# Will this change to a Trainium2 kernel pass its check?

The kernel runs 3 model parts in a row (gpt2xl, stablelm, starcoder3) on the 8 cores of one Trainium2 chip. It is written with Tile and Bass and kept as a source tree under src/, which a build step joins into one file. The check builds it, runs it in the instruction-level simulator with the race detector on, and compares the outputs with a reference. The source before the change passes.

## The change

~~~diff
--- a/src/common/down.py
+++ b/src/common/down.py
@@ -2,7 +2,7 @@
 from src.common.context import BF16, F32
 def new_part(cx, width):
     cx.parts += 1
-    return cx.arena.tile("part", [128, width], BF16, cx.parts % 3)
+    return cx.arena.tile("part", [128, width], BF16, cx.parts % 2)
 def partial_rows(cx, part, hid, kt, weights, width, cut):
     for lo in range(0, width, cut):
         acc = cx.arena.bank("acc", [128, cut], F32)
--- a/src/common/stream.py
+++ b/src/common/stream.py
@@ -5,10 +5,11 @@
     def __init__(self, cx):
         self.cx, self.loads = cx, 0
         self.ring = [cx.tc.alloc_semaphore(f"stream{i}") for i in range(RING)]
-    def load(self, tile, pieces, queues=("sync",), after=None):
+    def load(self, tile, pieces, queues=("sync",), after=None, short=False):
         sem = self.ring[self.loads % RING]
         self.loads += 1
-        pieces = [p for piece in pieces for p in short_runs(*piece)]
+        if short:
+            pieces = [p for piece in pieces for p in short_runs(*piece)]
         with self.cx.tc.tile_critical(name=f"load{self.loads}", done={(sem, 16 * len(pieces)): [tile]}):
             if after is not None:
                 self.cx.nc.sync.keepalive_nop([self.cx.nc.sync.lower_ap(after)])
@@ -39,7 +40,7 @@
             pieces = []
             for index, src in sources:
                 pieces += tiled(t[(slice(None), slice(None), *index)], src[128 * lo : min(rows, 128 * hi)], min(rows, 128 * hi) - 128 * lo)
-            cx.stream.load(t, pieces, after=after)
+            cx.stream.load(t, pieces, after=after, short=True)
             self.tiles.append(t)
             self.parts += [t[:, k] for k in range(hi - lo)]
     def __getitem__(self, k):
--- a/src/gpt2xl/config.py
+++ b/src/gpt2xl/config.py
@@ -5,6 +5,7 @@
 LAST_HEAD = 24 * HEAD
 FF_OWN, FF_LOCAL = 768, 256
 TILES = TOKENS // 128
+STEPS = ((0, 1), (2, 3), (4, 5))
 CHUNKS = {"A": (0, 1), "B": (2, 3, 4, 5)}
 EPS = 1e-5
 KT = ktiles(D)
--- a/src/gpt2xl/ln1.py
+++ b/src/gpt2xl/ln1.py
@@ -1,7 +1,6 @@
 from src.common import evac, mm, norms
 from src.common.context import BF16, F32
-from src.gpt2xl.config import CHUNKS, D, EPS, KT, OWN, PIECES, ROW_CHUNKS, TILES, span
-SECOND = (2, 3, 4, 5, "own")
+from src.gpt2xl.config import D, EPS, KT, OWN, PIECES, ROW_CHUNKS, TILES
 def load(cx, st, tiles, queues=("sync",)):
     x = cx.ins["gpt2xl_x"]
     for j in tiles:
@@ -9,7 +8,7 @@
             t = st.x[j] = cx.arena.tile("xo", [96, D], BF16)
             cx.stream.load(t, [(t[OWN * i : OWN * i + OWN], x[cx.own(128 * i, OWN, OWN), :]) for i in range(TILES)], queues)
         else:
-            t = st.x[j] = cx.arena.tile("x", [128, D], BF16, j % 4)
+            t = st.x[j] = cx.arena.tile("x", [128, D], BF16, j)
             cx.stream.load(t, [(t, x[128 * j : 128 * j + 128, :])], queues)
 def start(cx, st):
     st.hT = cx.arena.tile("hT", [128, 13, 768], BF16)
@@ -23,14 +22,14 @@
         n = st.n[j] = cx.arena.tile("no" if j == "own" else "n", list(st.x[j].shape), BF16, 0 if j == "own" else j % 4)
         norms.normalize(cx, n, st.x[j], stats[i], act=i % 2 == 1)
         yield
-def columns(cx, st, name, ring):
+def columns(cx, st, js, ring):
     gain, bias = (lambda k: cx.vec("g_a", k)), (lambda k: cx.vec("b_a", k))
-    if name == "own":
+    if js == "own":
         yield from norms.rows_to_columns(cx, st.hTo, [(st.n["own"], 0)], PIECES, gain, bias, ring)
     else:
-        first, count = span(name)
-        tiles = [(st.n[j], 128 * j - first) for j in CHUNKS[name]]
-        yield from norms.rows_to_columns(cx, st.hT[:, :, first : first + count], tiles, PIECES, gain, bias, ring)
+        first = 128 * js[0]
+        tiles = [(st.n[j], 128 * j - first) for j in js]
+        yield from norms.rows_to_columns(cx, st.hT[:, :, first : first + 128 * len(js)], tiles, PIECES, gain, bias, ring)
 def residual(cx, st):
     st.xbT = cx.arena.tile("xbT", [128, 13, 96], F32)
     for g in (0, 7):
--- a/src/gpt2xl/mlp_down.py
+++ b/src/gpt2xl/mlp_down.py
@@ -17,7 +17,7 @@
     down.sum_in_columns(cx, y, local, boxes, [cx.consts.stack16] * len(js), KT)
     split_rows(lambda a, b, c: nc.vector.tensor_tensor(a, b, c, ALU.add), st.y0T[:, :, own], y, st.xd[:, :, own])
     yield
-    rows = st.rows[name] = cx.arena.tile("y0r", [n, D], BF16, 0 if name == "A" else 1 + js[0] // 2 % 2)
+    rows = st.rows[name] = cx.arena.tile("y0r" if name == "A" else "y0rB", [n, D], BF16, 0 if name == "A" else js[0] // 2 - 1)
     down.columns_to_rows(cx, rows, st.y0T[:, :, own], KT)
     for i, j in enumerate(js):
         box = st.y0[j]
--- a/src/gpt2xl/plan.py
+++ b/src/gpt2xl/plan.py
@@ -5,7 +5,7 @@
 from src.gpt2xl.config import CHUNKS, D, FF_LOCAL, FF_OWN, LAST_HEAD, QKV, own_span, span
 LN2_PHASES = {"A": ("attn", "attn"), "B": ("ob", "mlpA")}
 REGIONS = [
-    Region("x", 3200, "ln1", "qkv", 4), Region("n", 3200, "ln1", "qkv", 4), Region("xo", 3200, "ln1", "qkv"), Region("no", 3200, "ln1", "qkv"),
+    Region("x", 3200, "ln1", "qkv", 6), Region("n", 3200, "ln1", "qkv", 4), Region("xo", 3200, "ln1", "qkv"), Region("no", 3200, "ln1", "qkv"),
     Region("hT", 19968, "ln1", "qkv"), Region("hTo", 2496, "ln1", "qkv"), Region("xbT", 4992, "ln1", "ob"),
     Region("w3", 14976, "ln1", "qkv"), Region("w2", 3328, "ln1", "qkv"), Region("w24", 4992, "ln1", "qkv"), Region("wo", 41600, "ln1", "ob"),
     Region("wup", 19968, "ln1", "mlpB"), Region("wupL", 6656, "ln1", "mlpA"),
@@ -18,15 +18,15 @@
     Region("mask24", 1536, "qkv", "attn"), Region("keys24", 3072, "ln1", "qkv"), Region("tok24", 4, "ln1", "qkv"),
     Region("mixT", 2496, "ln1", "ob"), Region("h2o", 2496, "attn", "mlpA"),
     Region("hidA", 3072, "mlpA", "mlpA"), Region("hidB", 6144, "mlpB", "l3c"), Region("hidL", 384, "attn", "l3c"),
-    Region("part", 4096, "mlpA", "l3c", 3), Region("xd", 4992, "attn", "l3c"),
-    Region("y0T", 2496, "mlpA", "l3c"), Region("y0r", 3200, "mlpA", "l3c", 3),
+    Region("part", 4096, "mlpA", "l3c", 2), Region("xd", 4992, "attn", "l3c"),
+    Region("y0T", 2496, "mlpA", "l3c"), Region("y0r", 3200, "mlpA", "l3c"), Region("y0rB", 3200, "l3b", "l3c", 2),
     Region("bv", 384, "ln1", "qkv"), Region("bkv", 256, "ln1", "qkv"),
     *(Region("ln2" + c + s, n * own_span(c)[1] * 13, *LN2_PHASES[c]) for c in CHUNKS for s, n in (("_x", 4), ("_t", 4), ("_sq", 2))),
     *(Region("ln2" + c + s, 4 * own_span(c)[1], *LN2_PHASES[c]) for c in CHUNKS for s in ("_mean", "_rstd", "_bits")),
 ]
 BOXES = {"kv24": ([96, 8, 128], "ln1", "attn"), "mix": ([128, 8, QKV], "ln1", "ob"), "h2A": ([128, 8, 13, 32], "ln1", "mlpA")}
 MIDDLE_BOXES = {"h2B": ([128, 8, 13, 64], "ob", "mlpB"), **{f"part{j}": ([128, D], "ob", "mlpA") for j in (0, 1)},
-                **{f"y0_{j}": ([128, D], "ob", "l3c") for j in (0, 1)}}
+                "y0_0": ([128, D], "ob", "l3a"), "y0_1": ([128, D], "ob", "l2n")}
 LATE_BOXES = {f"part{j}": ([128, D], "l3a", "l3c") for j in range(2, 6)}
 PUSHES, MIDDLE_PUSHES, LATE_PUSHES = 1 + 6 + 1, 1 + 2 + 2, 8
 def early_vectors(cx):
--- a/src/gpt2xl/qkv.py
+++ b/src/gpt2xl/qkv.py
@@ -1,6 +1,6 @@
 from src.common import evac, mm
 from src.common.context import ALU, BF16, F32
-from src.gpt2xl.config import CHUNKS, KP, QKV, span
+from src.gpt2xl.config import KP, QKV
 def start(cx, st):
     nc = cx.nc
     st.q01, st.q2, *st.k = (cx.arena.tile("qk", [128, 768], BF16, i) for i in range(5))
@@ -15,8 +15,8 @@
     yield
 def scaled(cx, out, in_, bias):
     cx.nc.vector.tensor_scalar(out, in_, bias, 0.125, ALU.add, ALU.mult)
-def chunk(cx, st, name):
-    first, count = span(name)
+def chunk(cx, st, js):
+    first, count = 128 * js[0], 128 * len(js)
     cols, w, v = slice(first, first + count), st.w3, cx.vec
     lhs = {"q01": lambda k: w[k][:, 0, 0:128], "k01": lambda k: w[k][:, 1, 0:128], "q2": lambda k: st.w2[:, k, :]}
     for m, at in lhs.items():
@@ -31,7 +31,7 @@
             scaled(cx, st.q2[0:64, cols], acc[0:64], v("q2")[0:64])
             evac.shift(cx, st.k[2][0:64, cols], acc[64:128], v("q2")[64:128], act=True)
         yield
-    for j in CHUNKS[name]:
+    for j in js:
         acc = cx.arena.bank("acc", [128, QKV], F32)
         mm.accumulate(cx, acc, [(st.hT[:, k, 128 * j : 128 * j + 128], w[k][:, 2, :]) for k, _ in KP])
         cx.nc.vector.tensor_tensor(st.v[:, j, :], acc, st.bv, ALU.add)
--- a/src/schedule.py
+++ b/src/schedule.py
@@ -7,11 +7,11 @@
 from src.common.stream import Stream
 from src.common.weave import by_hand, chain, run as run_stages, weave
 from src.gpt2xl import attention, head24, ln1, ln2, mlp_down, mlp_up, oproj, plan, qkv
-from src.gpt2xl.config import D
+from src.gpt2xl.config import D, STEPS
 from src.stablelm import down as down2, gate_up, norm as norm2, output as output2, plan as plan2
 from src.stablelm.config import D as D2
 from src.starcoder3 import cache, mix, norm as norm3, oproj as oproj3, plan as plan3, qkv as qkv3, scores
-PHASES = ["ln1", "qkv", "attn", "ob", "mlpA", "mlpB", "l2a", "l2b", "l3a", "l3b", "l3c"]
+PHASES = ["ln1", "qkv", "attn", "ob", "mlpA", "mlpB", "l2n", "l2a", "l2b", "l3a", "l3b", "l3c"]
 RINGS = {"acc": [(0, 1), (1, 1)], "tr": [(2, 1)], "mix": [(3, 1)], "wide": [(4, 2), (6, 2)], "half": [(4, 1), (6, 1)],
          "quad": [(4, 1), (5, 1), (6, 1), (7, 1)], "triple": [(4, 3)], "pair": [(0, 2)]}
 BOXES2 = plan2.BOXES | plan3.EARLY_BOXES
@@ -32,13 +32,18 @@
         layers(cx)
 def layers(cx):
     nc = cx.nc
-    st, st2, st3 = SimpleNamespace(x={}, x2={}, hid={}, sums={}, mix={}, rows={}), SimpleNamespace(wgu=[]), SimpleNamespace()
+    st, st2, st3 = SimpleNamespace(x={}, x2={}, hid={}, sums={}, mix={}, rows={}), SimpleNamespace(wgu=[], parts=[]), SimpleNamespace()
     ln1.load(cx, st, (0, 1))
     cx.consts, cx.vec = Consts(cx), Vectors()
     vectors = [cx.vec.load(cx, "vec0", plan.early_vectors(cx), "scalar")]
     plan.small_loads(cx, st)
     plan.qkv_loads(cx, st)
-    ln1.load(cx, st, (2, 3))
+    ln1.load(cx, st, (2, 3, 4, 5))
+    ln1.load(cx, st, ("own",), ("scalar",))
+    vectors += [cx.vec.load(cx, f"vec{i + 1}", v(cx), "scalar") for i, v in enumerate((plan.late_vectors, plan2.vectors, plan3.vectors))]
+    plan.last_head_loads(cx, st)
+    plan.o_loads(cx, st)
+    plan.up_loads(cx, st)
     ln1.start(cx, st)
     cx.ex = Exchange(cx)
     cx.ex.open(tiles(cx, plan.BOXES), plan.PUSHES)
@@ -46,25 +51,7 @@
     oproj.start(cx, st)
     head24.start(cx, st)
     with by_hand(cx):
-        run_stages(ln1.statistics(cx, st, (0, 1), 0))
-        cx.vec.turn(cx, vectors[0])
-        ln1.load(cx, st, (4, 5, "own"))
-        plan.last_head_loads(cx, st)
-        vectors += [cx.vec.load(cx, f"vec{i + 1}", v(cx), "sync") for i, v in enumerate((plan.late_vectors, plan2.vectors, plan3.vectors))]
-        plan.o_loads(cx, st)
-        plan.up_loads(cx, st)
-        run_stages(ln1.columns(cx, st, "A", "quad"), qkv.third_head(cx, st))
-        second = ln1.statistics(cx, st, ln1.SECOND, 2)
-        weave(qkv.chunk(cx, st, "A"), second)
-        weave(chain(ln1.columns(cx, st, "B", "acc"), ln1.columns(cx, st, "own", "acc")), attention.tiles(cx, st, (0, 1)))
-        weave(qkv.chunk(cx, st, "B"), chain(head24.project(cx, st), ln1.residual(cx, st)))
-        for v in vectors[1:]:
-            cx.vec.turn(cx, v)
-        plan.down_loads(cx, st)
-        ln2.start(cx, st)
-        mlp_up.start(cx, st)
-        weave(attention.tiles(cx, st, (2, 3, 4, 5)), chain(head24.attend(cx, st), oproj.chunk(cx, st, "A"), ln2.chunk(cx, st, "A")))
-        run_stages(mlp_up.local(cx, st, "A"))
+        first_half(cx, st, st2, st3, vectors)
         gathered = nc.dram_tensor("y0_gathered", [4, 128, D], BF16)
         gathered1 = nc.dram_tensor("y1_gathered", [2, 128, D2], BF16)
         cx.ex.open(tiles(cx, plan.MIDDLE_BOXES), plan.MIDDLE_PUSHES)
@@ -77,22 +64,45 @@
         weave(mlp_up.chunk(cx, st, "B"), mlp_down.finish(cx, st, "A", (0, 1)))
         plan2.gate_up_loads(cx, st2, (2, 3), after=st.y0[1])
         plan2.down_loads(cx, st2)
-        plan3.qkv_loads(cx, st3)
+        plan3.query_loads(cx, st3)
         cx.ex.open(tiles(cx, BOXES2), plan2.PUSHES + plan3.EARLY_PUSHES)
         run_stages(norm2.run(cx, st2, st.y0), gate_up.run(cx, st2))
-        plan3.value_loads(cx, st3)
+        plan3.key_loads(cx, st3)
         qkv3.rotation(cx, st3)
         cache.start(cx, st3)
         run_stages(down2.run(cx, st2, ("spec16", "spec8")))
-        run_stages(cache.run(cx, st3))
+        plan3.value_loads(cx, st3, after=cx.ex.boxes["spec8"])
         plan3.o_loads(cx, st3)
         cx.ex.open(tiles(cx, BOXES3) | {"y0_rest": gathered[:], "y1_gathered": gathered1[:]}, plan.LATE_PUSHES + plan2.LATE_PUSHES + plan3.PUSHES)
-        weave(chain(norm3.run(cx, st3, st.y0[0]), qkv3.run(cx, st3)), mlp_down.tile(cx, st, "B", 2))
-        weave(chain(norm3.residual(cx, st3), scores.queries(cx, st3), scores.new_keys(cx, st3), scores.run(cx, st3)), mlp_down.tile(cx, st, "B", 3))
-        weave(mix.run(cx, st3), chain(mlp_down.finish(cx, st, "B", (2, 3)), mlp_down.tile(cx, st, "B", 4)))
-        weave(chain(mix.columns(cx, st3), oproj3.run(cx, st3)), chain(mlp_down.tile(cx, st, "B", 5), output2.run(cx, st2, st.rows["A"])))
-        run_stages(mlp_down.finish(cx, st, "B", (4, 5)))
+        third_layer(cx, st, st2, st3)
     cx.ex.close()
+def first_half(cx, st, st2, st3, vectors):
+    a, b, c = STEPS
+    run_stages(ln1.statistics(cx, st, a, 0))
+    cx.vec.turn(cx, vectors[0])
+    run_stages(ln1.columns(cx, st, a, "quad"), qkv.third_head(cx, st))
+    weave(qkv.chunk(cx, st, a), ln1.statistics(cx, st, b, 2))
+    run_stages(ln1.columns(cx, st, b, "acc"))
+    weave(qkv.chunk(cx, st, b), (attention.tiles(cx, st, a), 2), ln1.statistics(cx, st, c, 4))
+    run_stages(ln1.columns(cx, st, c, "acc"))
+    weave(qkv.chunk(cx, st, c), (attention.tiles(cx, st, b), 2), ln1.statistics(cx, st, ("own",), 6))
+    plan.down_loads(cx, st)
+    plan3.key_value_loads(cx, st3)
+    for v in vectors[1:]:
+        cx.vec.turn(cx, v)
+    ln2.start(cx, st)
+    mlp_up.start(cx, st)
+    head = chain(ln1.columns(cx, st, "own", "acc"), head24.project(cx, st), ln1.residual(cx, st), head24.attend(cx, st))
+    weave(attention.tiles(cx, st, c), (chain(head, oproj.chunk(cx, st, "A"), ln2.chunk(cx, st, "A")), 2))
+    run_stages(mlp_up.local(cx, st, "A"))
+def third_layer(cx, st, st2, st3):
+    weave(norm3.run(cx, st3, st.y0[0]), cache.run(cx, st3))
+    weave(qkv3.run(cx, st3), mlp_down.tile(cx, st, "B", 2))
+    weave(chain(norm3.residual(cx, st3), scores.queries(cx, st3), scores.new_keys(cx, st3), scores.run(cx, st3)),
+          chain(output2.run(cx, st2, st.rows["A"]), mlp_down.tile(cx, st, "B", 3)))
+    weave(mix.run(cx, st3), chain(mlp_down.finish(cx, st, "B", (2, 3)), mlp_down.tile(cx, st, "B", 4)))
+    weave(chain(mix.columns(cx, st3), oproj3.run(cx, st3)), mlp_down.tile(cx, st, "B", 5))
+    run_stages(mlp_down.finish(cx, st, "B", (4, 5)))
 def tiles(cx, boxes):
     return {n: cx.arena.tile("box_" + n, s, BF16) for n, (s, _, _) in boxes.items()}
 def shape_bytes(shape):
--- a/src/stablelm/config.py
+++ b/src/stablelm/config.py
@@ -11,4 +11,6 @@
     if m < 12:
         return [(128 * m, 128, 0)]
     return [(1536, 64, 0), (0, 64, 64)] if m == 12 else [(128 * m - Y0, 128, 0)]
+GATE, TAIL, UP = 0, FF_OWN, FF_OWN + 64
+WIDTH = UP + FF_OWN
 
--- a/src/stablelm/gate_up.py
+++ b/src/stablelm/gate_up.py
@@ -1,17 +1,19 @@
 from src.common import mm
 from src.common.context import ACT, ALU, BF16, F32
-from src.stablelm.config import FF_OWN, TOKENS
+from src.stablelm.config import FF_OWN, GATE, TAIL, TOKENS, UP
 def run(cx, st):
     nc = cx.nc
     st.hid = cx.arena.tile("hid2", [128, 6, 256], BF16)
     nc.gpsimd.memset(st.hid[:, :, TOKENS:], 0.0)
+    for t in st.parts:
+        nc.vector.tensor_copy(t[:, :, TAIL : TAIL + 64], t[:, :, UP + FF_OWN - 64 :])
     project = lambda out, col: mm.accumulate(cx, out, [(st.wgu[k][:, col : col + 128], st.hT[:, k, :]) for k in range(16)])
     for m in range(6):
         both = m < 5
         acc = cx.arena.bank("acc", [128, 2, TOKENS], F32)
-        project(acc[:, 0], 128 * m)
+        project(acc[:, 0], GATE + 128 * m)
         if both:
-            project(acc[:, 1], FF_OWN + 64 + 128 * m)
+            project(acc[:, 1], UP + 128 * m)
         rows = slice(0, 128 if both else 64)
         up = acc[:, 1] if both else acc[64:128, 0]
         act = cx.arena.tile("silu", [128, TOKENS], F32, m % 2)
--- a/src/stablelm/plan.py
+++ b/src/stablelm/plan.py
@@ -1,33 +1,31 @@
 from src.common.arena import Region
 from src.common.context import BF16
 from src.common.stream import Weights, tiled
-from src.stablelm.config import D, FF_OWN, Y0
+from src.stablelm.config import D, FF_OWN, GATE, UP, WIDTH, Y0
 EIGHT = ("core_a", "core_b", "hbm")
 SHARDS = {"stablelm_w_gate": (None, EIGHT), "stablelm_w_up": (None, EIGHT), "stablelm_w_down": (EIGHT, None)}
 REGIONS = [
-    Region("wgu", 16 * 1408 * 2, "mlpA", "l2a"), Region("wdn2", 6 * D * 2, "mlpA", "l2b"),
-    Region("n2", 3200, "l2a", "l2a", 2), Region("h2T", 16 * 192 * 2, "l2a", "l2a"),
+    Region("wgu", 16 * WIDTH * 2, "mlpA", "l2a"), Region("wdn2", 6 * D * 2, "mlpA", "l2b"),
+    Region("n2", 3200, "l2n", "l2n", 2), Region("h2T", 16 * 192 * 2, "l2n", "l2a"),
     Region("silu", 768, "l2a", "l2a", 2), Region("hid2", 6 * 256 * 2, "l2a", "l2b"),
-    Region("y1T", 1024, "l3c", "l3c"), Region("y1r", 4096, "l3c", "l3c"),
+    Region("y1T", 1024, "l3b", "l3c"), Region("y1r", 4096, "l3b", "l3c"),
 ]
-BOXES = {"d2_0": ([128, D], "l2a", "l3c"), "d2_1": ([128, D], "l2a", "l3c")}
+BOXES = {"d2_0": ([128, D], "l2n", "l3c"), "d2_1": ([128, D], "l2n", "l3c")}
 PUSHES, LATE_PUSHES = 2, 2
 def vectors(cx):
     return [(n + "2", [(0, 0, v[:Y0]), (25, 0, v[Y0 + 384 :]), (26, 0, v[Y0 : Y0 + 384])]) for n in "gb" for v in [cx.ins[f"stablelm_{n}_m"]]]
 def gate_up_loads(cx, st, parts, after=None):
-    ins, half, row_bytes = cx.ins, FF_OWN, 2 * 2 * FF_OWN
-    columns = [("w_gate", 0, half, 0), ("w_up", half - 64, half, half), ("w_up", 0, half - 64, half + 64)]
     for lo, hi in ((4 * p, 4 * p + 4) for p in parts):
-        t = cx.arena.tile("wgu", [128, hi - lo, 2 * half], BF16, at=lo * row_bytes)
+        t = cx.arena.tile("wgu", [128, hi - lo, WIDTH], BF16, at=lo * WIDTH * 2)
         pieces = []
-        for name, a, b, at in columns:
-            w, out = ins["stablelm_" + name], slice(at, at + b - a)
+        for name, at in (("w_gate", GATE), ("w_up", UP)):
+            w, out = cx.ins["stablelm_" + name], slice(at, at + FF_OWN)
             if lo < 12:
-                pieces += tiled(t[:, :, out], w[128 * lo : 128 * hi, a:b], 128 * (hi - lo))
+                pieces += tiled(t[:, :, out], w[128 * lo : 128 * hi], 128 * (hi - lo))
             else:
-                pieces += [(t[0:64, 0, out], w[1536:Y0, a:b]), (t[64:128, 0, out], w[Y0 + 384 :, a:b])]
-                pieces += tiled(t[:, 1:4, out], w[Y0 : Y0 + 384, a:b], 384)
-        cx.stream.load(t, pieces, after=after)
+                pieces += [(t[0:64, 0, out], w[1536:Y0]), (t[64:128, 0, out], w[Y0 + 384 :])] + tiled(t[:, 1:4, out], w[Y0 : Y0 + 384], 384)
+        cx.stream.load(t, pieces, after=after, short=True)
+        st.parts.append(t)
         st.wgu += [t[:, k] for k in range(hi - lo)]
 def down_loads(cx, st):
     st.wdn = Weights(cx, "wdn2", [D], [((), cx.ins["stablelm_w_down"][:, :])], FF_OWN, (3,), pad=False)
--- a/src/starcoder3/cache.py
+++ b/src/starcoder3/cache.py
@@ -1,13 +1,11 @@
 from src.common import evac, mm
 from src.common.context import BF16
-from src.starcoder3.plan import cache_pieces
-from src.starcoder3.config import BLOCKS, HEAD, KEYS, PAIRS, PAST
+from src.starcoder3.config import BLOCKS, KEYS, PAIRS, PAST
 def start(cx, st):
     st.kT = cx.arena.tile("kT3", [128, PAIRS, KEYS], BF16)
 def run(cx, st):
     for i in range(PAIRS):
-        k = cx.arena.tile("kn", [128, BLOCKS, HEAD], BF16, i % 2)
-        cx.stream.load(k, cache_pieces(k, cx.ins["starcoder3_k_past"], i))
+        k = st.kn[i]
         turned = cx.arena.bank("wide", [128, BLOCKS, 128], BF16)
         for b in range(BLOCKS):
             mm.transpose(cx, turned[:, b, :], k[:, b, :])
--- a/src/starcoder3/plan.py
+++ b/src/starcoder3/plan.py
@@ -7,9 +7,9 @@
     "w_q": (None, EIGHT), "b_q": (EIGHT,), "w_k": (None, EIGHT), "b_k": (EIGHT,), "w_v": (None, EIGHT), "b_v": (EIGHT,),
     "k_past": (EIGHT, None, None, None), "v_past": (EIGHT, None, None, None), "w_o": (None, EIGHT), "b_o": (EIGHT,)}.items()}
 REGIONS = [
-    Region("wq3", 24 * OWN_COLS * 2, "l2a", "l3a"), Region("wkv3", 24 * 64 * 2, "l2a", "l3a"), Region("wo3", 24 * OWN_COLS * 2, "l3a", "l3c"),
-    Region("kn", BLOCKS * 128 * 2, "l2b", "l2b", 2), Region("kT3", PAIRS * KEYS * 2, "l2b", "l3b"), Region("v3", BLOCKS * 128 * 2, "l2b", "l3c", PAIRS),
-    Region("rot", 256, "l2b", "l3b"), Region("sgn", 4, "l2b", "l2b"), Region("bo3", OWN_COLS * 2, "l2b", "l3b"),
+    Region("wq3", 24 * OWN_COLS * 2, "l2a", "l3a"), Region("wkv3", 24 * 64 * 2, "attn", "l3a"), Region("wo3", 24 * OWN_COLS * 2, "l3a", "l3c"),
+    Region("kn", BLOCKS * 128 * 2, "l2b", "l3a", 6), Region("kT3", PAIRS * KEYS * 2, "l2b", "l3b"), Region("v3", BLOCKS * 128 * 2, "l2b", "l3c", PAIRS),
+    Region("rot", 256, "l2b", "l3b"), Region("sgn", 4, "l2b", "l3a"), Region("bo3", OWN_COLS * 2, "l2b", "l3b"),
     Region("x3T", 768, "l3a", "l3b"), Region("h3T", 1152, "l3a", "l3a"), Region("x3r", D * 2, "l3b", "l3b"), Region("x3o", OWN_COLS * 4, "l3b", "l3c"),
     *(Region("ln3" + n, size, "l3a", "l3a") for n, size in (("_c", 1536), ("_sq", 768), ("_t", 1536), ("_mean", 96), ("_rstd", 96), ("_bits", 96))),
     Region("q3T", 3 * TOKENS * 2, "l3a", "l3a"), Region("kv3T", TOKENS * 2, "l3a", "l3a"), Region("q3r", 448 * 2, "l3a", "l3b"),
@@ -17,7 +17,7 @@
     Region("p3", KEYS * 2, "l3b", "l3c", 2), Region("pt3", BLOCKS * 128 * 2, "l3c", "l3c", 2), Region("ptl", 256, "l3c", "l3c", 2),
     Region("mix3", 144, "l3c", "l3c"), Region("mix3r", OWN_COLS * 2, "l3c", "l3c"), Region("m3T", 24 * TOKENS * 2, "l3c", "l3c"), Region("y2o", OWN_COLS * 2, "l3c", "l3c"),
 ]
-EARLY_BOXES = {"spec16": ([128, Y1], "l2a", "l3a"), "spec8": ([64, Y1], "l2a", "l3a")}
+EARLY_BOXES = {"spec16": ([128, Y1], "l2n", "l3a"), "spec8": ([64, Y1], "l2n", "l3a")}
 BOXES = {"q3": ([24, OWN_COLS], "l3a", "l3b"), "kv3": ([1, 3, 2, 8, 32], "l3a", "l3c"), "m3": ([24, 8, OWN_COLS], "l3a", "l3c"),
          "y2": ([24, 8, OWN_COLS], "l3a", "l3c")}
 EARLY_PUSHES, PUSHES = 2, 2 + 1 + 1
@@ -25,17 +25,22 @@
     v = {k[11:]: a for k, a in cx.ins.items() if k.startswith("starcoder3_")}
     return [("g3", [(0, 0, v["g_a"])]), ("b3", [(0, 0, v["b_a"])]), ("bq3", [(0, 0, v["b_q"])]), ("bkv3", [(0, 0, v["b_k"]), (0, 32, v["b_v"])]),
             *((n, [(0, 0, v[n][0]), (1, 0, v[n][0])]) for n in ("cos", "sin"))]
-def qkv_loads(cx, st):
+def query_loads(cx, st):
+    st.wq = Weights(cx, "wq3", [OWN_COLS], [((), cx.ins["starcoder3_w_q"][:, :])], D, (12,))
+def key_value_loads(cx, st):
     ins = cx.ins
-    st.wq = Weights(cx, "wq3", [OWN_COLS], [((), ins["starcoder3_w_q"][:, :])], D, (12,))
     st.wkv = Weights(cx, "wkv3", [2, 32], [((i,), ins["starcoder3_" + n][:, :]) for i, n in enumerate(("w_k", "w_v"))], D)
 def cache_pieces(dst, cache, i):
     src = cache[i // 2, i % 2].rearrange("(p b) e -> p b e", b=BLOCKS)
     return [(dst[:, a:b], src[:, a:b]) for a, b in ((0, 4), (4, 8), (8, 11))]
-def value_loads(cx, st):
+def key_loads(cx, st):
+    st.kn = [cx.arena.tile("kn", [128, BLOCKS, HEAD], BF16, i) for i in range(PAIRS)]
+    for i, k in enumerate(st.kn):
+        cx.stream.load(k, cache_pieces(k, cx.ins["starcoder3_k_past"], i))
+def value_loads(cx, st, after):
     st.v = [cx.arena.tile("v3", [128, BLOCKS, HEAD], BF16, i) for i in range(PAIRS)]
     for i in range(PAIRS):
-        cx.stream.load(st.v[i], cache_pieces(st.v[i], cx.ins["starcoder3_v_past"], i))
+        cx.stream.load(st.v[i], cache_pieces(st.v[i], cx.ins["starcoder3_v_past"], i), after=after if i == 0 else None)
     st.bo = cx.arena.tile("bo3", [TOKENS, OWN_COLS], BF16)
     cx.stream.load(st.bo, [(st.bo, cx.ins["starcoder3_b_o"][:].partition_broadcast(TOKENS))])
 def o_loads(cx, st):
~~~

## Review

The change moves loads, splits PHASES, alters rings of tiles (part, x, y0r, kn) and makes short_runs optional. First question: how does the present src/schedule.py order phases, loads and exchanges?

~~~text
$ cat -n src/schedule.py | sed -n '1,80p'
1	from contextlib import ExitStack
2	from types import SimpleNamespace
3	from src.common.arena import Arena, Region
4	from src.common.consts import Consts, Vectors
5	from src.common.context import BF16, Context
6	from src.common.exchange import Exchange
7	from src.common.stream import Stream
8	from src.common.weave import by_hand, chain, run as run_stages, weave
9	from src.gpt2xl import attention, head24, ln1, ln2, mlp_down, mlp_up, oproj, plan, qkv
10	from src.gpt2xl.config import D
11	from src.stablelm import down as down2, gate_up, norm as norm2, output as output2, plan as plan2
12	from src.stablelm.config import D as D2
13	from src.starcoder3 import cache, mix, norm as norm3, oproj as oproj3, plan as plan3, qkv as qkv3, scores
14	PHASES = ["ln1", "qkv", "attn", "ob", "mlpA", "mlpB", "l2a", "l2b", "l3a", "l3b", "l3c"]
15	RINGS = {"acc": [(0, 1), (1, 1)], "tr": [(2, 1)], "mix": [(3, 1)], "wide": [(4, 2), (6, 2)], "half": [(4, 1), (6, 1)],
16	         "quad": [(4, 1), (5, 1), (6, 1), (7, 1)], "triple": [(4, 3)], "pair": [(0, 2)]}
17	BOXES2 = plan2.BOXES | plan3.EARLY_BOXES
18	BOXES3 = plan.LATE_BOXES | plan3.BOXES
19	ALL_BOXES = plan.BOXES | plan.MIDDLE_BOXES | BOXES2 | BOXES3
20	COMMON = [
21	    Region("ones", 256, "ln1", "l3c"), Region("ident", 256, "ln1", "l3c"), Region("causal", 256, "ln1", "attn"),
22	    Region("stack16", 32, "ln1", "l3c"), Region("stack8", 32, "ln1", "l3c"), *(Region(f"vec{i}", 256, "ln1", "l3c") for i in range(4)), *(Region(f"vec{i}_rows", 128, "ln1", "qkv") for i in range(4)),
23	    Region("ln_stats", 120, "ln1", "l2a", 7), *(Region("ln_" + n, 64, "ln1", "l2a", 7) for n in ("mv", "rstd", "bits", "var", "low")),
24	]
25	def run(tc, ins, outs):
26	    cx = Context(tc, ins, outs)
27	    cx.core, cx.parts, cx.lows = tc.nc.partition_id(), 0, 0
28	    with ExitStack() as stack:
29	        boxes = [Region("box_" + n, shape_bytes(s), a, b) for n, (s, a, b) in ALL_BOXES.items()]
30	        cx.arena = Arena(tc, stack, COMMON + plan.REGIONS + plan2.REGIONS + plan3.REGIONS + boxes, PHASES, RINGS)
31	        cx.stream = Stream(cx)
32	        layers(cx)
33	def layers(cx):
34	    nc = cx.nc
35	    st, st2, st3 = SimpleNamespace(x={}, x2={}, hid={}, sums={}, mix={}, rows={}), SimpleNamespace(wgu=[]), SimpleNamespace()
36	    ln1.load(cx, st, (0, 1))
37	    cx.consts, cx.vec = Consts(cx), Vectors()
38	    vectors = [cx.vec.load(cx, "vec0", plan.early_vectors(cx), "scalar")]
39	    plan.small_loads(cx, st)
40	    plan.qkv_loads(cx, st)
41	    ln1.load(cx, st, (2, 3))
42	    ln1.start(cx, st)
43	    cx.ex = Exchange(cx)
44	    cx.ex.open(tiles(cx, plan.BOXES), plan.PUSHES)
45	    qkv.start(cx, st)
46	    oproj.start(cx, st)
47	    head24.start(cx, st)
48	    with by_hand(cx):
49	        run_stages(ln1.statistics(cx, st, (0, 1), 0))
50	        cx.vec.turn(cx, vectors[0])
51	        ln1.load(cx, st, (4, 5, "own"))
52	        plan.last_head_loads(cx, st)
53	        vectors += [cx.vec.load(cx, f"vec{i + 1}", v(cx), "sync") for i, v in enumerate((plan.late_vectors, plan2.vectors, plan3.vectors))]
54	        plan.o_loads(cx, st)
55	        plan.up_loads(cx, st)
56	        run_stages(ln1.columns(cx, st, "A", "quad"), qkv.third_head(cx, st))
57	        second = ln1.statistics(cx, st, ln1.SECOND, 2)
58	        weave(qkv.chunk(cx, st, "A"), second)
59	        weave(chain(ln1.columns(cx, st, "B", "acc"), ln1.columns(cx, st, "own", "acc")), attention.tiles(cx, st, (0, 1)))
60	        weave(qkv.chunk(cx, st, "B"), chain(head24.project(cx, st), ln1.residual(cx, st)))
61	        for v in vectors[1:]:
62	            cx.vec.turn(cx, v)
63	        plan.down_loads(cx, st)
64	        ln2.start(cx, st)
65	        mlp_up.start(cx, st)
66	        weave(attention.tiles(cx, st, (2, 3, 4, 5)), chain(head24.attend(cx, st), oproj.chunk(cx, st, "A"), ln2.chunk(cx, st, "A")))
67	        run_stages(mlp_up.local(cx, st, "A"))
68	        gathered = nc.dram_tensor("y0_gathered", [4, 128, D], BF16)
69	        gathered1 = nc.dram_tensor("y1_gathered", [2, 128, D2], BF16)
70	        cx.ex.open(tiles(cx, plan.MIDDLE_BOXES), plan.MIDDLE_PUSHES)
71	        st.y0 = {j: cx.ex.boxes[f"y0_{j}"] if j < 2 else gathered[j - 2] for j in range(6)}
72	        run_stages(oproj.chunk(cx, st, "B"))
73	        plan2.gate_up_loads(cx, st2, (0, 1))
74	        weave(mlp_up.chunk(cx, st, "A"), (ln2.chunk(cx, st, "B"), 2))
75	        st.y0T = cx.arena.tile("y0T", [128, 13, 96], BF16)
76	        run_stages(mlp_down.tile(cx, st, "A", 0), mlp_down.tile(cx, st, "A", 1), mlp_up.local(cx, st, "B"))
77	        weave(mlp_up.chunk(cx, st, "B"), mlp_down.finish(cx, st, "A", (0, 1)))
78	        plan2.gate_up_loads(cx, st2, (2, 3), after=st.y0[1])
79	        plan2.down_loads(cx, st2)
80	        plan3.qkv_loads(cx, st3)
~~~

The question now: how does src/common/arena.py place regions over the phases?

~~~text
$ cat -n src/common/arena.py | sed -n '1,80p'
1	import random
2	from dataclasses import dataclass
3	PARTITION_BYTES = 212_480
4	BANK_BYTES = 2048
5	@dataclass(frozen=True)
6	class Region:
7	    name: str
8	    bytes: int
9	    first: str
10	    last: str
11	    slots: int = 1
12	    @property
13	    def span(self):
14	        return -(-self.bytes // 32) * 32 * self.slots
15	def place(regions, live, rank):
16	    placed, offsets, top = [], {}, 0
17	    for r in sorted(regions, key=rank):
18	        a, b = live[r.name]
19	        at = 0
20	        for lo, hi, first, last in placed:
21	            if first <= b and a <= last and lo < at + r.span:
22	                at = max(at, hi)
23	        offsets[r.name] = at
24	        top = max(top, at + r.span)
25	        placed.append((at, at + r.span, a, b))
26	        placed.sort()
27	    return offsets, top
28	def fit(regions, phases, tries=400):
29	    live = {r.name: (phases.index(r.first), phases.index(r.last)) for r in regions}
30	    best = None
31	    for seed in range(tries):
32	        shake = random.Random(seed)
33	        weight = {r.name: r.span * (1 + (seed > 0) * shake.uniform(-0.6, 0.6)) for r in regions}
34	        offsets, top = place(regions, live, lambda r: (-weight[r.name], r.name))
35	        if best is None or top < best[1]:
36	            best = offsets, top
37	        if top <= PARTITION_BYTES:
38	            return best
39	    raise AssertionError(f"SBUF plan needs {best[1]} bytes per partition")
40	class Arena:
41	    def __init__(self, tc, stack, regions, phases, rings):
42	        self.regions = {r.name: r for r in regions}
43	        self.offsets, self.top = fit(regions, phases)
44	        self.sbuf = stack.enter_context(tc.sbuf_pool(name="arena", bufs=1))
45	        self.psum = stack.enter_context(tc.psum_pool(name="banks", bufs=1))
46	        self.rings, self.turn, self.made = rings, dict.fromkeys(rings, 0), 0
47	    def tile(self, name, shape, dtype, slot=0, at=0):
48	        r = self.regions[name]
49	        size = dtype_bytes(dtype)
50	        for n in shape[1:]:
51	            size *= n
52	        assert at + size <= r.bytes and slot < r.slots, (name, shape, at + size, r.bytes)
53	        self.made += 1
54	        where = self.offsets[name] + slot * (r.span // r.slots) + at
55	        return self.sbuf.tile(list(shape), dtype, offset=where, name=f"{name}_{self.made}", tag=f"{name}_{self.made}")
56	    def bank(self, ring, shape, dtype):
57	        runs = self.rings[ring]
58	        first, count = runs[self.turn[ring] % len(runs)]
59	        self.turn[ring] += 1
60	        size = dtype_bytes(dtype)
61	        for n in shape[1:]:
62	            size *= n
63	        assert size <= count * BANK_BYTES, (ring, shape)
64	        self.made += 1
65	        return self.psum.tile(list(shape), dtype, offset=first * BANK_BYTES, name=f"{ring}_{self.made}", tag=f"{ring}_{self.made}")
66	def dtype_bytes(dtype):
67	    return 4 if "32" in str(dtype) else 2
~~~

Which phase-crossing order do the lines from 80 on of src/schedule.py give to the third layer?

~~~text
$ cat -n src/schedule.py | sed -n '80,110p'
80	        plan3.qkv_loads(cx, st3)
81	        cx.ex.open(tiles(cx, BOXES2), plan2.PUSHES + plan3.EARLY_PUSHES)
82	        run_stages(norm2.run(cx, st2, st.y0), gate_up.run(cx, st2))
83	        plan3.value_loads(cx, st3)
84	        qkv3.rotation(cx, st3)
85	        cache.start(cx, st3)
86	        run_stages(down2.run(cx, st2, ("spec16", "spec8")))
87	        run_stages(cache.run(cx, st3))
88	        plan3.o_loads(cx, st3)
89	        cx.ex.open(tiles(cx, BOXES3) | {"y0_rest": gathered[:], "y1_gathered": gathered1[:]}, plan.LATE_PUSHES + plan2.LATE_PUSHES + plan3.PUSHES)
90	        weave(chain(norm3.run(cx, st3, st.y0[0]), qkv3.run(cx, st3)), mlp_down.tile(cx, st, "B", 2))
91	        weave(chain(norm3.residual(cx, st3), scores.queries(cx, st3), scores.new_keys(cx, st3), scores.run(cx, st3)), mlp_down.tile(cx, st, "B", 3))
92	        weave(mix.run(cx, st3), chain(mlp_down.finish(cx, st, "B", (2, 3)), mlp_down.tile(cx, st, "B", 4)))
93	        weave(chain(mix.columns(cx, st3), oproj3.run(cx, st3)), chain(mlp_down.tile(cx, st, "B", 5), output2.run(cx, st2, st.rows["A"])))
94	        run_stages(mlp_down.finish(cx, st, "B", (4, 5)))
95	    cx.ex.close()
96	def tiles(cx, boxes):
97	    return {n: cx.arena.tile("box_" + n, s, BF16) for n, (s, _, _) in boxes.items()}
98	def shape_bytes(shape):
99	    size = 2
100	    for n in shape[1:]:
101	        size *= n
102	    return size
~~~

What regions and load functions does src/gpt2xl/plan.py hold, and which phases does each box claim?

~~~text
$ cat -n src/gpt2xl/plan.py | sed -n '1,80p'
1	import numpy as np
2	from src.common.arena import Region
3	from src.common.context import BF16, F32
4	from src.common.stream import Weights
5	from src.gpt2xl.config import CHUNKS, D, FF_LOCAL, FF_OWN, LAST_HEAD, QKV, own_span, span
6	LN2_PHASES = {"A": ("attn", "attn"), "B": ("ob", "mlpA")}
7	REGIONS = [
8	    Region("x", 3200, "ln1", "qkv", 4), Region("n", 3200, "ln1", "qkv", 4), Region("xo", 3200, "ln1", "qkv"), Region("no", 3200, "ln1", "qkv"),
9	    Region("hT", 19968, "ln1", "qkv"), Region("hTo", 2496, "ln1", "qkv"), Region("xbT", 4992, "ln1", "ob"),
10	    Region("w3", 14976, "ln1", "qkv"), Region("w2", 3328, "ln1", "qkv"), Region("w24", 4992, "ln1", "qkv"), Region("wo", 41600, "ln1", "ob"),
11	    Region("wup", 19968, "ln1", "mlpB"), Region("wupL", 6656, "ln1", "mlpA"),
12	    Region("wdn", 19200, "attn", "l3c"), Region("wdnL", 6400, "attn", "l3c"),
13	    Region("qk", 1536, "ln1", "attn", 5), Region("v", 2304, "ln1", "attn"),
14	    Region("p", 1536, "qkv", "attn", 3), Region("pt", 1536, "qkv", "attn", 3), Region("mixr", 384, "qkv", "attn", 2),
15	    Region("small", 32, "ln1", "l3c", 9),
16	    Region("p24", 1536, "attn", "attn"), Region("pt24", 1536, "attn", "attn"),
17	    Region("kvr", 256, "qkv", "attn"), Region("q24", 192, "ln1", "attn"), Region("k24", 1536, "ln1", "attn"),
18	    Region("mask24", 1536, "qkv", "attn"), Region("keys24", 3072, "ln1", "qkv"), Region("tok24", 4, "ln1", "qkv"),
19	    Region("mixT", 2496, "ln1", "ob"), Region("h2o", 2496, "attn", "mlpA"),
20	    Region("hidA", 3072, "mlpA", "mlpA"), Region("hidB", 6144, "mlpB", "l3c"), Region("hidL", 384, "attn", "l3c"),
21	    Region("part", 4096, "mlpA", "l3c", 3), Region("xd", 4992, "attn", "l3c"),
22	    Region("y0T", 2496, "mlpA", "l3c"), Region("y0r", 3200, "mlpA", "l3c", 3),
23	    Region("bv", 384, "ln1", "qkv"), Region("bkv", 256, "ln1", "qkv"),
24	    *(Region("ln2" + c + s, n * own_span(c)[1] * 13, *LN2_PHASES[c]) for c in CHUNKS for s, n in (("_x", 4), ("_t", 4), ("_sq", 2))),
25	    *(Region("ln2" + c + s, 4 * own_span(c)[1], *LN2_PHASES[c]) for c in CHUNKS for s in ("_mean", "_rstd", "_bits")),
26	]
27	BOXES = {"kv24": ([96, 8, 128], "ln1", "attn"), "mix": ([128, 8, QKV], "ln1", "ob"), "h2A": ([128, 8, 13, 32], "ln1", "mlpA")}
28	MIDDLE_BOXES = {"h2B": ([128, 8, 13, 64], "ob", "mlpB"), **{f"part{j}": ([128, D], "ob", "mlpA") for j in (0, 1)},
29	                **{f"y0_{j}": ([128, D], "ob", "l3c") for j in (0, 1)}}
30	LATE_BOXES = {f"part{j}": ([128, D], "l3a", "l3c") for j in range(2, 6)}
31	PUSHES, MIDDLE_PUSHES, LATE_PUSHES = 1 + 6 + 1, 1 + 2 + 2, 8
32	def early_vectors(cx):
33	    v = {k[7:]: a for k, a in cx.ins.items() if k.startswith("gpt2xl_")}
34	    q, k = v["b_q"], v["b_k"]
35	    return [("g_a", [(0, 0, v["g_a"])]), ("b_a", [(0, 0, v["b_a"])]), ("q01", [(0, 0, q[cx.own(0, QKV, 128)])]), ("k01", [(0, 0, k[cx.own(0, QKV, 128)])]),
36	            ("q2", [(0, 0, q[cx.own(128, QKV, 64)]), (1, 0, k[cx.own(128, QKV, 64)])]), ("q24", [(0, 0, q[LAST_HEAD:])]), ("b_o", [(0, 0, v["b_o"])])]
37	def late_vectors(cx):
38	    v = {k[7:]: a for k, a in cx.ins.items() if k.startswith("gpt2xl_")}
39	    return [*((n, [(0, 0, v[n])]) for n in ("g_m", "b_m", "b_down")), ("b_up", [(0, 0, v["b_up"][cx.own(0, FF_OWN, FF_OWN)])]),
40	            ("b_upL", [(0, 0, v["b_up"][8 * FF_OWN :])])]
41	def small_loads(cx, st):
42	    ins, load = cx.ins, cx.stream.load
43	    st.bv = cx.arena.tile("bv", [128, QKV], BF16)
44	    load(st.bv, [(st.bv, ins["gpt2xl_b_v"][cx.own(0, QKV, QKV)].partition_broadcast(128))], ("scalar",))
45	    st.bkv = cx.arena.tile("bkv", [96, 2, 64], BF16)
46	    load(st.bkv, [(st.bkv[:, i], ins["gpt2xl_" + n][LAST_HEAD:].partition_broadcast(96)) for i, n in enumerate(("b_k", "b_v"))], ("scalar",))
47	    numbers = np.array([[128 * j + 16 * c + a for j in range(6) for a in range(16)] for c in range(8)], np.float32)
48	    table = cx.nc.inline_tensor(numbers, "own_tokens")
49	    st.tok24 = cx.arena.tile("tok24", [96, 1], F32)
50	    load(st.tok24, [(st.tok24, table[cx.own(0, 1, 1), :].rearrange("o p -> p o"))], ("scalar",))
51	def qkv_loads(cx, st):
52	    names, ins = ("w_q", "w_k", "w_v"), cx.ins
53	    st.w3 = Weights(cx, "w3", [3, QKV], [((i,), ins["gpt2xl_" + n][:, cx.own(0, QKV, QKV)]) for i, n in enumerate(names)], D, (6,))
54	def last_head_loads(cx, st):
55	    names, ins = ("w_q", "w_k", "w_v"), cx.ins
56	    st.w24 = Weights(cx, "w24", [3, 64], [((i,), ins["gpt2xl_" + n][:, LAST_HEAD:]) for i, n in enumerate(names)], D)
57	def o_loads(cx, st):
58	    st.wo = Weights(cx, "wo", [D], [((), cx.ins["gpt2xl_w_o"])], D, (3, 6, 9))
59	def up_loads(cx, st):
60	    up = cx.ins["gpt2xl_w_up"]
61	    st.wup = Weights(cx, "wup", [FF_OWN], [((), up[:, cx.own(0, FF_OWN, FF_OWN)])], D, (6,))
62	    st.wupL = Weights(cx, "wupL", [FF_LOCAL], [((), up[:, 8 * FF_OWN :])], D)
63	def down_loads(cx, st):
64	    down = cx.ins["gpt2xl_w_down"]
65	    st.wdn = Weights(cx, "wdn", [D], [((), down[cx.own(0, FF_OWN, FF_OWN), :])], FF_OWN, (3,))
66	    st.wdnL = Weights(cx, "wdnL", [D], [((), down[8 * FF_OWN :, :])], FF_LOCAL)
~~~

plan.py lines 8 to 19 end no, xo, hTo, w24 and keys24 at qkv, while line 12 starts wdn at attn; the change puts down_loads before their last readers. arena.py lines 15 to 39 share bytes between regions whose phases do not overlap. Which tiles does head24.py read in project and attend, both of which the change places behind the down and key-value loads?

~~~text
$ cat -n src/gpt2xl/head24.py | sed -n '1,70p'
1	from src.common import evac, mm, softmax
2	from src.common.consts import MASKED
3	from src.common.context import ALU, BF16, F32
4	from src.gpt2xl import qkv
5	from src.gpt2xl.config import KP
6	def start(cx, st):
7	    st.q24 = cx.arena.tile("q24", [128, 96], BF16)
8	    cx.nc.gpsimd.memset(st.q24[64:128], 0.0)
9	    st.k24 = cx.arena.tile("k24", [128, 768], BF16)
10	    cx.nc.gpsimd.memset(st.k24[64:128], 0.0)
11	    st.keys24 = cx.arena.tile("keys24", [96, 768], F32)
12	    cx.nc.gpsimd.iota(st.keys24, [[16, 8], [128, 6], [1, 16]], base=0, channel_multiplier=0, allow_small_or_imprecise_dtypes=True)
13	def project(cx, st):
14	    w = st.w24
15	    acc = cx.arena.bank("acc", [96, 2, 64], F32)
16	    mm.accumulate(cx, acc, [(st.hTo[:, k, :], w[k][:, 1:3, :]) for k, _ in KP])
17	    rows = cx.arena.tile("kvr", [96, 2, 64], BF16)
18	    cx.nc.vector.tensor_tensor(rows, acc, st.bkv, ALU.add)
19	    cx.ex.gather_side(cx.ex.boxes["kv24"], rows.rearrange("p i c -> p (i c)"))
20	    acc = cx.arena.bank("acc", [64, 96], F32)
21	    mm.accumulate(cx, acc, [(w[k][:, 0, :], st.hTo[:, k, :]) for k, _ in KP])
22	    qkv.scaled(cx, st.q24[0:64], acc, cx.vec("q24")[0:64])
23	    st.mask24 = cx.arena.tile("mask24", [96, 768], BF16)
24	    cx.nc.vector.tensor_scalar(st.mask24, st.keys24, st.tok24, MASKED, ALU.is_gt, ALU.mult)
25	    yield
26	def attend(cx, st):
27	    nc, ident, kv = cx.nc, cx.consts.ident, cx.ex.boxes["kv24"]
28	    keys = st.k24
29	    turned = cx.arena.bank("tr", [64, 8, 96], BF16)
30	    for r in range(8):
31	        mm.transpose(cx, turned[:, r, :], kv[:, r, 0:64])
32	    evac.copy(cx, keys[0:64], turned.rearrange("e r t -> e (r t)"))
33	    yield
34	    s = cx.arena.bank("pair", [96, 768], F32)
35	    for lo, hi in ((0, 512), (512, 768)):
36	        nc.tensor.matmul(s[:, lo:hi], st.q24, keys[:, lo:hi], start=True, stop=False)
37	        nc.tensor.matmul(s[:, lo:hi], ident[:96, :96], st.mask24[:, lo:hi], start=False, stop=True)
38	    p = cx.arena.tile("p24", [96, 768], BF16)
39	    sums, low = (cx.arena.tile("small", [96, 1], F32, i) for i in (7, 8))
40	    softmax.exponentials(cx, p, sums, s, 1.0, low)
41	    nc.vector.reciprocal(sums, sums)
42	    nc.vector.tensor_scalar_mul(p, p, sums)
43	    yield
44	    pt = cx.arena.tile("pt24", [96, 8, 96], BF16)
45	    turned = cx.arena.bank("tr", [96, 8, 96], BF16)
46	    for r in range(8):
47	        mm.transpose(cx, turned[:, r, :], p[:, 96 * r : 96 * r + 96])
48	    evac.copy(cx, pt, turned)
49	    yield
50	    mix = cx.arena.bank("acc", [64, 96], F32)
51	    mm.accumulate(cx, mix, [(kv[:, r, 64:128], pt[:, r, :]) for r in range(8)])
52	    evac.copy(cx, st.mixT[0:64, 12, :], mix)
53	    yield
~~~

The placing alone does not say what happens if an older tile is read after a newer one takes its bytes. Where do the docs treat overlapping tiles with explicit offsets?

~~~text
$ grep -rnE 'overlap|released|use after|stale' docs
(library or docs, not printed)
~~~

The grep in docs pointed to docs/trainium-docs/programming-models/02-tile.md: line 48 on tiles placed at offsets, lines 36 and 69 on pools that lie on the bytes of released pools. Which waits does Tile add between overlapping tiles, and what follows when an older tile is read after a newer one is written?

~~~text
$ cat -n docs/trainium-docs/programming-models/02-tile.md | sed -n '20,95p'
(library or docs, not printed)
~~~

02-tile.md line 48 makes a first write wait for the last use of tiles written earlier on its bytes; line 62 gives a deadlock at the compile when one and the same instruction has its input and its output in two different tiles that share bytes. head24.py lines 16 to 24 read w24, hTo, bkv, keys24 and tok24. Which tiles does ln1.py read in columns, residual and statistics, since some of these now run after the down loads?

~~~text
$ cat -n src/gpt2xl/ln1.py | sed -n '1,50p'
1	from src.common import evac, mm, norms
2	from src.common.context import BF16, F32
3	from src.gpt2xl.config import CHUNKS, D, EPS, KT, OWN, PIECES, ROW_CHUNKS, TILES, span
4	SECOND = (2, 3, 4, 5, "own")
5	def load(cx, st, tiles, queues=("sync",)):
6	    x = cx.ins["gpt2xl_x"]
7	    for j in tiles:
8	        if j == "own":
9	            t = st.x[j] = cx.arena.tile("xo", [96, D], BF16)
10	            cx.stream.load(t, [(t[OWN * i : OWN * i + OWN], x[cx.own(128 * i, OWN, OWN), :]) for i in range(TILES)], queues)
11	        else:
12	            t = st.x[j] = cx.arena.tile("x", [128, D], BF16, j % 4)
13	            cx.stream.load(t, [(t, x[128 * j : 128 * j + 128, :])], queues)
14	def start(cx, st):
15	    st.hT = cx.arena.tile("hT", [128, 13, 768], BF16)
16	    st.hTo = cx.arena.tile("hTo", [128, 13, 96], BF16)
17	    for t in (st.hT, st.hTo):
18	        cx.nc.gpsimd.memset(t[64:128, 12], 0.0)
19	    st.n = {}
20	def statistics(cx, st, tiles, slot):
21	    stats = yield from norms.row_stats(cx, [st.x[j] for j in tiles], ROW_CHUNKS, EPS, slot)
22	    for i, j in enumerate(tiles):
23	        n = st.n[j] = cx.arena.tile("no" if j == "own" else "n", list(st.x[j].shape), BF16, 0 if j == "own" else j % 4)
24	        norms.normalize(cx, n, st.x[j], stats[i], act=i % 2 == 1)
25	        yield
26	def columns(cx, st, name, ring):
27	    gain, bias = (lambda k: cx.vec("g_a", k)), (lambda k: cx.vec("b_a", k))
28	    if name == "own":
29	        yield from norms.rows_to_columns(cx, st.hTo, [(st.n["own"], 0)], PIECES, gain, bias, ring)
30	    else:
31	        first, count = span(name)
32	        tiles = [(st.n[j], 128 * j - first) for j in CHUNKS[name]]
33	        yield from norms.rows_to_columns(cx, st.hT[:, :, first : first + count], tiles, PIECES, gain, bias, ring)
34	def residual(cx, st):
35	    st.xbT = cx.arena.tile("xbT", [128, 13, 96], F32)
36	    for g in (0, 7):
37	        turned = cx.arena.bank("acc", [128, 7, 96], BF16)
38	        for k, first, rows in KT[g : g + 7]:
39	            mm.transpose(cx, turned[:rows, k - g, :], st.x["own"][:, first : first + rows])
40	        for k, first, rows in KT[g : g + 7]:
41	            evac.shift(cx, st.xbT[:rows, k, :], turned[:rows, k - g, :], cx.vec("b_o", k)[:rows], act=g == 0)
42	        yield
~~~

ln1.py line 39 reads xo, and columns reads no, after the down loads in the change. What regions and boxes does src/starcoder3/plan.py declare, for the placement with the changed phases?

~~~text
$ cat -n src/starcoder3/plan.py | sed -n '1,50p'
1	from src.common.arena import Region
2	from src.common.context import BF16
3	from src.common.stream import Weights
4	from src.starcoder3.config import BLOCKS, D, HEAD, KEYS, OWN_COLS, PAIRS, TOKENS, Y1
5	EIGHT = ("core_a", "core_b", "hbm")
6	SHARDS = {"starcoder3_" + n: s for n, s in {
7	    "w_q": (None, EIGHT), "b_q": (EIGHT,), "w_k": (None, EIGHT), "b_k": (EIGHT,), "w_v": (None, EIGHT), "b_v": (EIGHT,),
8	    "k_past": (EIGHT, None, None, None), "v_past": (EIGHT, None, None, None), "w_o": (None, EIGHT), "b_o": (EIGHT,)}.items()}
9	REGIONS = [
10	    Region("wq3", 24 * OWN_COLS * 2, "l2a", "l3a"), Region("wkv3", 24 * 64 * 2, "l2a", "l3a"), Region("wo3", 24 * OWN_COLS * 2, "l3a", "l3c"),
11	    Region("kn", BLOCKS * 128 * 2, "l2b", "l2b", 2), Region("kT3", PAIRS * KEYS * 2, "l2b", "l3b"), Region("v3", BLOCKS * 128 * 2, "l2b", "l3c", PAIRS),
12	    Region("rot", 256, "l2b", "l3b"), Region("sgn", 4, "l2b", "l2b"), Region("bo3", OWN_COLS * 2, "l2b", "l3b"),
13	    Region("x3T", 768, "l3a", "l3b"), Region("h3T", 1152, "l3a", "l3a"), Region("x3r", D * 2, "l3b", "l3b"), Region("x3o", OWN_COLS * 4, "l3b", "l3c"),
14	    *(Region("ln3" + n, size, "l3a", "l3a") for n, size in (("_c", 1536), ("_sq", 768), ("_t", 1536), ("_mean", 96), ("_rstd", 96), ("_bits", 96))),
15	    Region("q3T", 3 * TOKENS * 2, "l3a", "l3a"), Region("kv3T", TOKENS * 2, "l3a", "l3a"), Region("q3r", 448 * 2, "l3a", "l3b"),
16	    Region("qp", PAIRS * 32 * 2, "l3b", "l3b"), Region("kn3", PAIRS * 2, "l3b", "l3b"),
17	    Region("p3", KEYS * 2, "l3b", "l3c", 2), Region("pt3", BLOCKS * 128 * 2, "l3c", "l3c", 2), Region("ptl", 256, "l3c", "l3c", 2),
18	    Region("mix3", 144, "l3c", "l3c"), Region("mix3r", OWN_COLS * 2, "l3c", "l3c"), Region("m3T", 24 * TOKENS * 2, "l3c", "l3c"), Region("y2o", OWN_COLS * 2, "l3c", "l3c"),
19	]
20	EARLY_BOXES = {"spec16": ([128, Y1], "l2a", "l3a"), "spec8": ([64, Y1], "l2a", "l3a")}
21	BOXES = {"q3": ([24, OWN_COLS], "l3a", "l3b"), "kv3": ([1, 3, 2, 8, 32], "l3a", "l3c"), "m3": ([24, 8, OWN_COLS], "l3a", "l3c"),
22	         "y2": ([24, 8, OWN_COLS], "l3a", "l3c")}
23	EARLY_PUSHES, PUSHES = 2, 2 + 1 + 1
24	def vectors(cx):
25	    v = {k[11:]: a for k, a in cx.ins.items() if k.startswith("starcoder3_")}
26	    return [("g3", [(0, 0, v["g_a"])]), ("b3", [(0, 0, v["b_a"])]), ("bq3", [(0, 0, v["b_q"])]), ("bkv3", [(0, 0, v["b_k"]), (0, 32, v["b_v"])]),
27	            *((n, [(0, 0, v[n][0]), (1, 0, v[n][0])]) for n in ("cos", "sin"))]
28	def qkv_loads(cx, st):
29	    ins = cx.ins
30	    st.wq = Weights(cx, "wq3", [OWN_COLS], [((), ins["starcoder3_w_q"][:, :])], D, (12,))
31	    st.wkv = Weights(cx, "wkv3", [2, 32], [((i,), ins["starcoder3_" + n][:, :]) for i, n in enumerate(("w_k", "w_v"))], D)
32	def cache_pieces(dst, cache, i):
33	    src = cache[i // 2, i % 2].rearrange("(p b) e -> p b e", b=BLOCKS)
34	    return [(dst[:, a:b], src[:, a:b]) for a, b in ((0, 4), (4, 8), (8, 11))]
35	def value_loads(cx, st):
36	    st.v = [cx.arena.tile("v3", [128, BLOCKS, HEAD], BF16, i) for i in range(PAIRS)]
37	    for i in range(PAIRS):
38	        cx.stream.load(st.v[i], cache_pieces(st.v[i], cx.ins["starcoder3_v_past"], i))
39	    st.bo = cx.arena.tile("bo3", [TOKENS, OWN_COLS], BF16)
40	    cx.stream.load(st.bo, [(st.bo, cx.ins["starcoder3_b_o"][:].partition_broadcast(TOKENS))])
41	def o_loads(cx, st):
42	    st.wo = Weights(cx, "wo3", [OWN_COLS], [((), cx.ins["starcoder3_w_o"][:, :])], D, (12,))
~~~

The new phase l2n holds n2 while wq3 starts at l2a, yet query_loads is traced before norm2.run. What does norm2.run write and read, in particular n2, h2T, y0_0 and y0_1?

~~~text
$ cat -n src/stablelm/norm.py | sed -n '1,60p'
1	from src.common import norms
2	from src.common.context import BF16
3	from src.stablelm.config import EPS, PIECES, REPEATS, ROW_CHUNKS, TOKENS, Y0
4	def run(cx, st, y0):
5	    tiles = []
6	    x = [y0[0], y0[1][:64]]
7	    stats = yield from norms.row_stats(cx, x, ROW_CHUNKS, EPS, 0)
8	    for j, s in enumerate(stats):
9	        n = cx.arena.tile("n2", [x[j].shape[0], Y0], BF16, j)
10	        norms.normalize(cx, n, x[j], s, act=j == 1)
11	        tiles.append((n, 128 * j))
12	    yield
13	    st.hT = cx.arena.tile("h2T", [128, 16, TOKENS], BF16)
14	    yield from norms.rows_to_columns(cx, st.hT, tiles, PIECES, lambda k: cx.vec("g2", k), lambda k: cx.vec("b2", k), "quad", REPEATS)
~~~

The lines show that query_loads writes wq3 (phases l2a to l3a) before stablelm/norm.py line 9 makes n2 (l2n alone). The box y0_0 now ends at l3a. Does norm3.run or norm3.residual read y0_0 after the l3b phase begins, and which tiles do they write beside it?

~~~text
$ cat -n src/starcoder3/norm.py | sed -n '1,75p'
1	from src.common import down, evac, mm, norms
2	from src.common.context import ALU, BF16, F32
3	from src.stablelm.config import COLUMNS, y0_columns
4	from src.starcoder3.config import D, EPS, KT, OWN_COLS, TOKENS, Y1
5	def run(cx, st, y0):
6	    nc, c = cx.nc, cx.consts
7	    x = cx.arena.bank("acc", [128, 16, TOKENS], F32)
8	    residual = lambda m: [(y0[0:48, col : col + n], c.ident[0:48, 1:48:2], slice(base, base + n)) for col, n, base in y0_columns(m)]
9	    boxes = [(cx.ex.boxes["spec16"], 0), (cx.ex.boxes["spec8"], 16)]
10	    down.sum_in_columns(cx, x, residual, boxes, [c.stack16, c.stack8], COLUMNS)
11	    st.x = cx.arena.tile("x3T", [128, 16, TOKENS], BF16)
12	    evac.copy(cx, st.x, x, act=False)
13	    yield
14	    st.h = cx.arena.tile("h3T", [128, 24, TOKENS], BF16)
15	    work = cx.arena.tile("ln3_c", [128, 16, TOKENS], F32)
16	    yield from norms.columns(cx, st.h, st.x, work, KT, D, EPS, cx.vec("g3", 0, 24), cx.vec("b3", 0, 24), "ln3")
17	def residual(cx, st):
18	    nc = cx.nc
19	    turned = cx.arena.bank("wide", [TOKENS, Y1], BF16)
20	    for m, col, n in COLUMNS:
21	        mm.transpose(cx, turned[:, col : col + n], st.x[:, m, :])
22	    rows = cx.arena.tile("x3r", [TOKENS, D], BF16)
23	    evac.copy(cx, rows[:, :Y1], turned)
24	    evac.copy(cx, rows[:, Y1:], turned[:, : D - Y1])
25	    st.xo = cx.arena.tile("x3o", [TOKENS, OWN_COLS], F32)
26	    nc.vector.tensor_tensor(st.xo, rows[:, cx.own(0, OWN_COLS, OWN_COLS)], st.bo, ALU.add)
27	    yield
~~~

The wq3 and n2 hazard still lacks the reader of wq3. Which engine reads st.wq in src/starcoder3/qkv.py?

~~~text
$ cat -n src/starcoder3/qkv.py | sed -n '1,50p'
1	from src.common import evac, mm
2	from src.common.context import ALU, BF16, F32
3	from src.starcoder3.config import HEAD, OWN_COLS, TOKENS
4	def rotation(cx, st):
5	    nc, ident = cx.nc, cx.consts.ident
6	    sgn = cx.arena.tile("sgn", [128, 1], F32)
7	    nc.vector.tensor_copy(sgn, cx.vec("sin"))
8	    nc.vector.tensor_scalar_mul(sgn[64:128], sgn[64:128], -1.0)
9	    st.rot = cx.arena.tile("rot", [128, 128], BF16)
10	    nc.vector.tensor_scalar_mul(st.rot, ident, cx.vec("cos"))
11	    for a, b in ((slice(0, 64), slice(64, 128)), (slice(64, 128), slice(0, 64))):
12	        nc.vector.scalar_tensor_tensor(st.rot[:, a], ident[:, b], sgn, st.rot[:, a], ALU.mult, ALU.add)
13	def run(cx, st):
14	    acc = cx.arena.bank("mix", [128, 4, TOKENS], F32)
15	    qT = cx.arena.tile("q3T", [128, 3, TOKENS], BF16)
16	    kvT = cx.arena.tile("kv3T", [64, TOKENS], BF16)
17	    for h in range(3):
18	        mm.accumulate(cx, acc[:, h], [(st.wq[k][:, HEAD * h : HEAD * h + HEAD], st.h[:, k, :]) for k in range(24)])
19	        evac.shift(cx, qT[:, h], acc[:, h], cx.vec("bq3", h))
20	        yield
21	    mm.accumulate(cx, acc[0:64, 3], [(st.wkv[k].rearrange("p i c -> p (i c)"), st.h[:, k, :]) for k in range(24)])
22	    evac.shift(cx, kvT, acc[0:64, 3], cx.vec("bkv3")[0:64])
23	    yield
24	    turned = cx.arena.bank("acc", [TOKENS, 448], F32)
25	    for h in range(3):
26	        cx.nc.tensor.matmul(turned[:, HEAD * h : HEAD * h + HEAD], qT[:, h], st.rot, start=True, stop=True)
27	    cx.nc.tensor.matmul(turned[:, OWN_COLS:], kvT, cx.consts.ident[0:64, 0:64], start=True, stop=True)
28	    rows = cx.arena.tile("q3r", [TOKENS, 448], BF16)
29	    evac.copy(cx, rows, turned)
30	    cx.ex.scatter_rows(cx.ex.boxes["q3"], rows[:, :OWN_COLS])
31	    cx.ex.push(cx.ex.boxes["kv3"], rows[:, OWN_COLS:], "R (S t u) (i c) -> S u t i R c", "rearrange", S=8, t=3, u=1, i=2, c=32)
32	    yield
~~~

starcoder3/qkv.py line 18 reads wq3 in matmuls after norm2. The placement of n2 in the fitted seed was not fully computed. The question for the check is whether n2 and wq3 form a cycle.

## Verdict

1. The change adds phase l2n before l2a and cuts n2 to l2n alone. wq3 keeps l2a to l3a, but query_loads is still traced before norm2.run.
2. Before, n2 and wq3 both lived in l2a, so place() in arena.py lines 20 to 22 kept their bytes apart. Now it may share them.
3. If shared, stablelm/norm.py line 10 writes n2 after the traced wq3 load. By 02-tile.md line 48 it waits for the last use of wq3, the matmuls of starcoder3/qkv.py line 18. Those need the hidden state of norm3, which follows norm2: a cycle.
4. The placement in the fitted seed was not fully computed; the overlap stays likely, not shown.
5. down_loads comes before the last readers of no, hTo, w24 and xo, and these tiles were written earlier in the trace.
6. y0_1 is last read by norm2, y0_0 by norm3.run; y0rB slots are 0 and 1; closed. gate_up columns 704 to 767 are copied before use; closed.
7. The n2 and wq3 cycle weighs most.

Forecast: deadlock.

## The check

~~~text
tile_stack_gpt2xl_stablelm_starcoder3.py: 37 modules, 1243 lines
E   concourse.bass_interp.DeadlockException: Deadlock detected!
E   Tile kn_351_2677 (needed by I-4006, InstRemoteWaitInc from src/common/stream.py:13) is waiting for a slot of tag 'kn_351' (without tag= or offset=, a tile's tag is its name) of pool 'arena' (bufs=1); live tiles on the bytes of that tag's free slots: wgu_274_1868.
E   Tile kn_352_2678 (needed by I-4011, InstRemoteWaitInc from src/common/stream.py:13) is waiting for a slot of tag 'kn_352' (without tag= or offset=, a tile's tag is its name) of pool 'arena' (bufs=1); live tiles on the bytes of that tag's free slots: wgu_274_1868.
E   Tile kn_353_2679 (needed by I-4016, InstRemoteWaitInc from src/common/stream.py:13) is waiting for a slot of tag 'kn_353' (without tag= or offset=, a tile's tag is its name) of pool 'arena' (bufs=1); live tiles on the bytes of that tag's free slots: wgu_274_1868.
E   Tile kn_354_2680 (needed by I-4021, InstRemoteWaitInc from src/common/stream.py:13) is waiting for a slot of tag 'kn_354' (without tag= or offset=, a tile's tag is its name) of pool 'arena' (bufs=1); live tiles on the bytes of that tag's free slots: wgu_274_1868.
E   Tile kn_355_2681 (needed by I-4026, InstRemoteWaitInc from src/common/stream.py:13) is waiting for a slot of tag 'kn_355' (without tag= or offset=, a tile's tag is its name) of pool 'arena' (bufs=1); live tiles on the bytes of that tag's free slots: wgu_274_1868, wgu_275_1876.
E   Tile kn_356_2682 (needed by I-4031, InstRemoteWaitInc from src/common/stream.py:13) is waiting for a slot of tag 'kn_356' (without tag= or offset=, a tile's tag is its name) of pool 'arena' (bufs=1); live tiles on the bytes of that tag's free slots: wgu_275_1876.
E   Tile v3_370_2801 (needed by I-4036, InstRemoteWaitInc from src/common/stream.py:13) is waiting for a slot of tag 'v3_370' (without tag= or offset=, a tile's tag is its name) of pool 'arena' (bufs=1); live tiles on the bytes of that tag's free slots: box_y0_1_270_1677.
E   Tile v3_371_2802 (needed by I-4041, InstRemoteWaitInc from src/common/stream.py:13) is waiting for a slot of tag 'v3_371' (without tag= or offset=, a tile's tag is its name) of pool 'arena' (bufs=1); live tiles on the bytes of that tag's free slots: box_y0_1_270_1677.
E   Tile wo3_377_2849 (needed by I-4071, InstRemoteWaitInc from src/common/stream.py:13) is waiting for a slot of tag 'wo3_377' (without tag= or offset=, a tile's tag is its name) of pool 'arena' (bufs=1); live tiles on the bytes of that tag's free slots: wgu_275_1876, wgu_315_2317.
E   Tile wo3_378_2854 (needed by I-4076, InstRemoteWaitInc from src/common/stream.py:13) is waiting for a slot of tag 'wo3_378' (without tag= or offset=, a tile's tag is its name) of pool 'arena' (bufs=1); live tiles on the bytes of that tag's free slots: wgu_315_2317.
E   Tile n2_331_2417 (needed by I-2418, InstTensorScalarPtr from src/common/norms.py:40) is waiting for a slot of tag 'n2_331' (without tag= or offset=, a tile's tag is its name) of pool 'arena' (bufs=1); live tiles on the bytes of that tag's free slots: wq3_319_2369.
E   If tiles on the same bytes must be live at the same time, give one of them other bytes, for example with offset= or a larger ring window.
Core 0 deadlocked waiting for tile slot kn_351_2677 (space=SB, bytes=360448, tag=Some("kn_351_arena_102")) in I-4006
Core 0 deadlocked waiting for tile slot kn_352_2678 (space=SB, bytes=360448, tag=Some("kn_352_arena_102")) in I-4011
Core 0 deadlocked waiting for tile slot kn_353_2679 (space=SB, bytes=360448, tag=Some("kn_353_arena_102")) in I-4016
Core 0 deadlocked waiting for tile slot kn_354_2680 (space=SB, bytes=360448, tag=Some("kn_354_arena_102")) in I-4021
Core 0 deadlocked waiting for tile slot kn_355_2681 (space=SB, bytes=360448, tag=Some("kn_355_arena_102")) in I-4026
Core 0 deadlocked waiting for tile slot kn_356_2682 (space=SB, bytes=360448, tag=Some("kn_356_arena_102")) in I-4031
Core 0 deadlocked waiting for tile slot v3_370_2801 (space=SB, bytes=360448, tag=Some("v3_370_arena_102")) in I-4036
Core 0 deadlocked waiting for tile slot v3_371_2802 (space=SB, bytes=360448, tag=Some("v3_371_arena_102")) in I-4041
Core 0 deadlocked waiting for tile slot wo3_377_2849 (space=SB, bytes=1179648, tag=Some("wo3_377_arena_102")) in I-4071
Core 0 deadlocked waiting for tile slot wo3_378_2854 (space=SB, bytes=1179648, tag=Some("wo3_378_arena_102")) in I-4076
Core 0 deadlocked waiting for tile slot n2_331_2417 (space=SB, bytes=409600, tag=Some("n2_331_arena_102")) in I-2418
(cores stuck: [0]; every core's waits and its program are in check.log)
1 failed
~~~

## Finding the cause

The check printed n2_331 waiting on the live tile wq3_319 at norms.py line 40, which answers that the two tiles do share bytes. The question for this run is whether starting the wq3 region at l2n removes the cycle and still fits.

Tile's scheduler names n2_331 (norms.py line 40) waiting for a slot on bytes held by wq3_319; the kn, v3 and wo3 loads behind it wait for wgu and box_y0_1, which free after norm2 and gate_up. In src/schedule.py layers, query_loads writes wq3 before run_stages(norm2.run) writes n2, and the matmuls of src/starcoder3/qkv.py line 18, the use of wq3, come later in the order of the tensor engine and need norm3, so norm2. The change split l2n off l2a and moved n2 to l2n alone in src/stablelm/plan.py, but Region wq3 in src/starcoder3/plan.py still starts at l2a. place() therefore saw no shared phase and gave both the same bytes.

~~~diff
--- a/src/starcoder3/plan.py
+++ b/src/starcoder3/plan.py
@@ -7,7 +7,7 @@
     "w_q": (None, EIGHT), "b_q": (EIGHT,), "w_k": (None, EIGHT), "b_k": (EIGHT,), "w_v": (None, EIGHT), "b_v": (EIGHT,),
     "k_past": (EIGHT, None, None, None), "v_past": (EIGHT, None, None, None), "w_o": (None, EIGHT), "b_o": (EIGHT,)}.items()}
 REGIONS = [
-    Region("wq3", 24 * OWN_COLS * 2, "l2a", "l3a"), Region("wkv3", 24 * 64 * 2, "attn", "l3a"), Region("wo3", 24 * OWN_COLS * 2, "l3a", "l3c"),
+    Region("wq3", 24 * OWN_COLS * 2, "l2n", "l3a"), Region("wkv3", 24 * 64 * 2, "attn", "l3a"), Region("wo3", 24 * OWN_COLS * 2, "l3a", "l3c"),
     Region("kn", BLOCKS * 128 * 2, "l2b", "l3a", 6), Region("kT3", PAIRS * KEYS * 2, "l2b", "l3b"), Region("v3", BLOCKS * 128 * 2, "l2b", "l3c", PAIRS),
     Region("rot", 256, "l2b", "l3b"), Region("sgn", 4, "l2b", "l3a"), Region("bo3", OWN_COLS * 2, "l2b", "l3b"),
     Region("x3T", 768, "l3a", "l3b"), Region("h3T", 1152, "l3a", "l3a"), Region("x3r", D * 2, "l3b", "l3b"), Region("x3o", OWN_COLS * 4, "l3b", "l3c"),
~~~

The check likely passes: wq3 and n2 share the phase l2n and get separate bytes, so the scheduler finds no cycle. The open risk is that no seed of fit() places all regions within 212480 bytes.

~~~text
tile_stack_gpt2xl_stablelm_starcoder3.py: 37 modules, 1243 lines
Relative error of output 0 in the simulator: 3.837e-03
Relative error of output 1 in the simulator: 5.463e-03
Relative error of output 2 in the simulator: 6.046e-03
1 passed
~~~

## Why

The change moved Region n2 in src/stablelm/plan.py from l2a to the new phase l2n, while wq3 in src/starcoder3/plan.py still began at l2a, so place() in src/common/arena.py could let their bytes meet. query_loads writes wq3 before norm2.run writes n2, but the matmuls of src/starcoder3/qkv.py line 18, which read wq3, need norm3 and so norm2. Tile's scheduler stopped the build with n2_331 waiting on the bytes of the live wq3_319. Starting wq3 at l2n was the one edit, and the check passed.

With wq3 loaded ahead of norm2.run each time, the build failed where wq3 and n2 had no declared phase in common and their bytes met, and held where they had one: l2a before the change, l2n after the edit.

Read before the verdict: src/schedule.py:1-80, src/common/arena.py:1-80, src/schedule.py:80-110, src/gpt2xl/plan.py:1-80, src/gpt2xl/head24.py:1-70, docs/trainium-docs/programming-models/02-tile.md:20-95, src/gpt2xl/ln1.py:1-50, src/starcoder3/plan.py:1-50, src/stablelm/norm.py:1-60, src/starcoder3/norm.py:1-75, src/starcoder3/qkv.py:1-50.
